# Will this change to a Trainium2 kernel pass its check?

The kernel runs 3 model parts in a row (unet, mamba780, pythia1b) on the 8 cores of one Trainium2 chip. It is written with Tile and Bass and kept as a source tree under src/, which a build step joins into one file. The check builds it, runs it in the instruction-level simulator with the race detector on, and compares the outputs with a reference. The source before the change passes.

## The change

~~~diff
--- a/src/mamba/conv.py
+++ b/src/mamba/conv.py
@@ -1,16 +1,17 @@
 from src.common.kernel import ACT, ALU
 TAPS = (3, 4, 0, 1, 2)
 LEFT = 8
+PLACE = (1, 2, 0, 3, 4)
 def pad(k):
     k.dve.memset(k.sb["uS"][:, :, 0:LEFT], 0.0).then_inc(k.sem("mc.dv"), 1)
 def scale(k, x):
     v = k.dve
     v.wait_ge(k.sem("mn.dv"), 2)
-    v.wait_ge(k.sem("mj.pe"), 2 + x)
+    v.wait_ge(k.sem("mj.pe"), 2 + PLACE[x])
     v.tensor_tensor(k.sb["uS"][:, x, LEFT : LEFT + 384], k.ps[1 + x][:, 0:384], k.sb["Rb"][:], ALU.mult).then_inc(k.sem("mc.dv"), 1)
 def taps(k, x):
     pe, s = k.pe, k.sb
-    pe.wait_ge(k.sem("mc.dv"), 2 + x)
+    pe.wait_ge(k.sem("mc.dv"), 2 + PLACE[x])
     for j in range(4):
         at = LEFT - 3 + j
         mm = pe.matmul(k.ps[1 + x][:, 0:384], s["dg"][:, 4 * TAPS[x] + j], s["uS"][:, x, at : at + 384], start=(j == 0), stop=(j == 3))
--- a/src/mamba/decay.py
+++ b/src/mamba/decay.py
@@ -21,6 +21,10 @@
     v.wait_ge(dv, 3)
     na = s["na"][:].unsqueeze(1).to_broadcast([128, 3, 6])
     v.scalar_tensor_tensor(blocks(s["da"][:]), blocks(s["dt"][:]), -1.0, na, ALU.mult, ALU.mult).then_inc(dv, 1)
+    v.wait_ge(dv, 4)
+    v.tensor_copy(s["dah"][:], s["da"][:]).then_inc(dv, 1)
+    v.wait_ge(dv, 5)
+    v.tensor_tensor(s["dal"][:], s["da"][:], s["dah"][:], ALU.subtract).then_inc(dv, 1)
 def cumulate(k, bank):
     s, pe, v, a, dv, ac = k.sb, k.pe, k.dve, k.act, k.sem("md.dv"), k.sem("md.ac")
     pe.wait_ge(dv, 4)
@@ -29,28 +33,28 @@
     v.wait_ge(k.sem("md.pe"), 1)
     v.tensor_scalar(s["nrl"][:], bank[:, 0:18], -1.0, None, ALU.mult).then_inc(dv, 1)
     v.tensor_copy(s["tot"][:], bank[:, 18:36]).then_inc(dv, 1)
-    v.wait_ge(dv, 6)
+    v.wait_ge(dv, 8)
     v.tensor_tensor(s["de"][:], s["tot"][:], s["nrl"][:], ALU.add).then_inc(dv, 1)
-    a.wait_ge(dv, 7)
+    a.wait_ge(dv, 9)
     a.activation(s["er"][:], s["nrl"][:], ACT.Exp, scale=-1.0).then_inc(ac, 1)
     a.activation(s["de"][:], s["de"][:], ACT.Exp).then_inc(ac, 1)
     a.activation(s["et"][:], s["tot"][:], ACT.Exp).then_inc(ac, 1)
-def fades(k, ring):
+def fades(k, g, bank):
     s, pe, a, fp, fa = k.sb, k.pe, k.act, k.sem("mf.pe"), k.sem("mf.ac")
-    for g in range(5):
-        n = 4 if g < 4 else 2
-        bank = ring[g % 2]
-        if g == 0:
-            pe.wait_ge(k.sem("md.dv"), 7)
-        elif g >= 2:
-            pe.wait_ge(fa, 4 * (g - 1))
-        pe.matmul(bank[:, 0 : 128 * n], s["eye_bf"][:], s["mask4"][:, 0 : 128 * n], start=True, stop=False)
-        for i in range(n):
-            q = 4 * g + i
-            mm = pe.matmul(bank[:, 128 * i : 128 * i + 128], s["da"][:, q : q + 1].to_broadcast([128, 128]), s["tri"][:], start=False, stop=(i == n - 1))
-        mm.then_inc(fp, 1)
-        a.wait_ge(fp, g + 1)
-        for i in range(n):
-            q = 4 * g + i
-            a.activation(s["E"][:, q], bank[:, 128 * i : 128 * i + 128], ACT.Exp, bias=s["nrl"][:, q : q + 1]).then_inc(fa, 1)
+    n = 4 if g < 4 else 2
+    if g == 0:
+        pe.wait_ge(k.sem("md.dv"), 9)
+    elif g >= 2:
+        pe.wait_ge(fa, 4 * (g - 1))
+    pe.matmul(bank[:, 0 : 128 * n], s["eye_bf"][:], s["mask4"][:, 0 : 128 * n], start=True, stop=False)
+    for i in range(n):
+        q = 4 * g + i
+        for term in ("dah", "dal"):
+            mm = pe.matmul(bank[:, 128 * i : 128 * i + 128], s[term][:, q : q + 1].to_broadcast([128, 128]), s["tri_bf"][:], start=False,
+                           stop=(i == n - 1 and term == "dal"))
+    mm.then_inc(fp, 1)
+    a.wait_ge(fp, g + 1)
+    for i in range(n):
+        q = 4 * g + i
+        a.activation(s["E"][:, q], bank[:, 128 * i : 128 * i + 128], ACT.Exp, bias=s["nrl"][:, q : q + 1]).then_inc(fa, 1)
 
--- a/src/mamba/gate.py
+++ b/src/mamba/gate.py
@@ -5,7 +5,7 @@
     k.act.activation(k.sb["sz"][:, c], bank[:, 0:MINE], ACT.Silu, scale=k.sb["rst"][:, c : c + 1]).then_inc(k.sem("mg.ac"), 1)
 def gate(k, c, bank):
     s, v, a = k.sb, k.dve, k.act
-    v.wait_ge(k.sem("ms.pe"), 8 - c)
+    v.wait_ge(k.sem("ms.pe"), 10 - 2 * c)
     v.wait_ge(k.sem("mg.ac"), 3 - c)
     y = bank[:, 0:MINE]
     if c:
@@ -26,17 +26,19 @@
         mm = pe.transpose(b[:, 128 * m : 128 * m + 128], s["mg"][:, c, 128 * m : 128 * m + 128], s["eye_bf"][:])
     mm.then_inc(k.sem("mg.pe"), 1)
     v.wait_ge(k.sem("mg.pe"), n)
-    for lo, hi in ((104, 128), (0, 104)) if c == 2 else ((0, 128),):
-        gain = s["gcol"][:, 14:17].unsqueeze(2).to_broadcast([128, 3, hi - lo])
-        src = b[:, 0:384].rearrange("p (m t) -> p m t", m=3)[:, :, lo:hi]
-        v.tensor_tensor(s["gT"][:, :, 128 * c + lo : 128 * c + hi], src, gain, ALU.mult).then_inc(k.sem("mg.t"), 1)
+    src = b[:, 0:384].rearrange("p (m t) -> p m t", m=3)
+    gain = s["gcol"][:, 14:17].unsqueeze(2)
+    if c == 2:
+        v.tensor_tensor(s["gT24"][:], src[:, :, 104:128], gain.to_broadcast([128, 3, 24]), ALU.mult).then_inc(k.sem("mg.t"), 1)
+    v.tensor_tensor(s["gT"][:, :, 128 * c : 128 * c + 128], src, gain.to_broadcast([128, 3, 128]), ALU.mult).then_inc(k.sem("mg.t"), 1)
 def send24(k):
     s, p = k.sb, k.pool
     how = dict(remote_sem=k.sem("mg.r24"), local_sem=k.sem("mg.l"))
     p.wait_ge(k.sem("mg.sq"), 1)
     p.remote_dma_broadcast_einops(s["ssg24"][:].unsqueeze(2), s["ssq"][104:128, 2:3], repeat="R p i -> S p R i", **how)
     p.wait_ge(k.sem("mg.t"), 1)
-    p.remote_dma_broadcast_einops(s["G24"][:], s["gT"][:, :, 360:384], repeat="R p m t -> S p (R m) t", **how)
+    dst = s["G24"][:].rearrange("p (r m) t -> p r (m t)", r=8)
+    p.remote_dma_broadcast_einops(dst, s["gT24"][:].rearrange("p m t -> p (m t)"), repeat="R p f -> S p R f", **how)
 def send(k):
     s, p = k.sb, k.pool
     how = dict(remote_sem=k.sem("mg.r"), local_sem=k.sem("mg.l"))
--- a/src/mamba/norm.py
+++ b/src/mamba/norm.py
@@ -2,17 +2,15 @@
 from src.common.kernel import ACT, ALU
 from src.mamba.config import CH, CHUNKS, EPS
 GATHER = 4
-SPLIT = (("mn.sqp", range(0, 2)), ("mn.sqd", range(2, 6)), ("mn.sqa", range(6, 10)))
+SPLIT = (("mn.sqd", range(0, 6)), ("mn.sqa", range(6, 10)))
 def squares(k):
     y, sq = k.sb["yT"], k.sb["sq"]
-    for eng in (k.pool, k.dve, k.act):
+    for eng in (k.dve, k.act):
         for piece, value in (("A", 48), ("F", 96), ("B", 48)):
             eng.wait_ge(arrival(k, GATHER, piece), value)
     for ch in SPLIT[0][1]:
-        k.pool.tensor_tensor(sq[:, ch], y[:, ch], y[:, ch], ALU.mult).then_inc(k.sem("mn.sqp"), 1)
+        k.dve.tensor_tensor(sq[:, ch], y[:, ch], y[:, ch], ALU.mult).then_inc(k.sem("mn.sqd"), 1)
     for ch in SPLIT[1][1]:
-        k.dve.tensor_tensor(sq[:, ch], y[:, ch], y[:, ch], ALU.mult).then_inc(k.sem("mn.sqd"), 1)
-    for ch in SPLIT[2][1]:
         k.act.activation(sq[:, ch], y[:, ch], ACT.Square).then_inc(k.sem("mn.sqa"), 1)
 def sums(k, bank):
     s, pe, v, tp, dv = k.sb, k.pe, k.dve, k.sem("mn.pe"), k.sem("mn.dv")
--- a/src/mamba/plan.py
+++ b/src/mamba/plan.py
@@ -6,6 +6,7 @@
 KC = CHUNKS + EXTRA
 PLAN = pack("CONST", 4096, [("tri", (P, 128), F32), ("ones_f", (P, 128), F32), ("mask4", (P, 512), BF), ("mask_f", (P, 512), F32)])
 PLAN += pack("MW", 0, [("win", (P, KC, WIDTH), BF)])
+PLAN += pack("CONST", 1632, [("tri_bf", (P, 128), BF), ("dah", (P, 18), BF), ("dal", (P, 18), BF)])
 PLAN += pack("MO", 0, [("wom", (P, 24, OUT), BF)])
 PLAN += pack("UG", 0, [("G", (P, 24, 384), BF)])
 PLAN += pack("UA", 6400, [
@@ -16,7 +17,7 @@
     ("link", (P, 384), BF), ("put2", (P, 2, 128), BF), ("y1a", (P, 3, OUT_A), BF), ("y1b", (P, 3, OUT_B), BF), ("xb", (P, 3, OUT_B), BF),
     ("G24", (P, 24, 24), BF), ("ssg24", (24, 8), F32), ("y24", (24, OUT), BF), ("x24", (24, OUT), BF)])
 PLAN += pack("MA", 0, [("sq", (P, CHUNKS, 384), BF)])
-PLAN += pack("MA", 0, [("sz", (P, 3, MINE), BF), ("mg", (P, 3, MINE), BF), ("gT", (P, 3, 384), BF), ("sqj", (P, MINE), BF)])
+PLAN += pack("MA", 0, [("sz", (P, 3, MINE), BF), ("mg", (P, 3, MINE), BF), ("gT", (P, 3, 384), BF), ("gT24", (P, 3, 24), BF), ("sqj", (P, MINE), BF)])
 PLAN += pack("MA", 7680, [("Rb", (P, 384), F32), ("uS", (P, 5, 392), BF), ("valT", (P, 3, 384), BF), ("putT", (P, 384), BF), ("getT", (P, 384), BF)])
 PLAN += pack("MA", 16992, [
     ("dg", (P, 20, 128), BF), ("dskip", (P, 3, 128), BF), ("mvrow", (17, 128), BF), ("trow", (4, 640), BF), ("brow3", (1, 18), BF),
--- a/src/mamba/prep.py
+++ b/src/mamba/prep.py
@@ -41,6 +41,7 @@
     v.memset(s["wcol"][:, 0:1], 2.0)
     v.memset(s["wcol"][0:96, 1:2], 2.0)
     v.memset(s["wcol"][0:16, 8:10], 2.0)
+    v.tensor_copy(s["tri_bf"][:], s["tri"][:])
     v.tensor_copy(s["sel"][:], s["selx"][:]).then_inc(dv, 1)
 def diagonals(k):
     s, v = k.sb, k.dve
--- a/src/mamba/ssd.py
+++ b/src/mamba/ssd.py
@@ -4,10 +4,24 @@
     return ap.rearrange("p (h e) -> p h e", h=HEADS)
 def over(col, c, n):
     return col[:, HEADS * c : HEADS * c + HEADS].unsqueeze(2).to_broadcast([128, HEADS, n])
+def link(k, bank):
+    s, pe, a, v = k.sb, k.pe, k.act, k.dve
+    pe.wait_ge(k.sem("mc.ac"), 2)
+    for c in range(3):
+        t = slice(128 * c, 128 * c + 128)
+        mm = pe.matmul(bank[:, t], s["putT"][:, t], s["getT"][:, t])
+    mm.then_inc(k.sem("ms.pe"), 1)
+    a.wait_ge(k.sem("ms.pe"), 1)
+    a.copy(s["link"][:], bank[:, 0:384]).then_inc(k.sem("ms.ac"), 1)
+    v.wait_ge(k.sem("ms.ac"), 1)
+    for c in range(3):
+        v.wait_ge(k.sem("mf.ac"), 6 * c + 6)
+        e = s["E"][:, 6 * c : 6 * c + 6]
+        v.tensor_tensor(e, e, s["link"][:, 128 * c : 128 * c + 128].unsqueeze(1).to_broadcast([128, HEADS, 128]), ALU.mult).then_inc(k.sem("ms.dv"), 1)
 def turn(k):
-    s, pe, sp, ac = k.sb, k.pe, k.sem("ms.pe"), k.sem("mc.ac")
+    s, pe, sp = k.sb, k.pe, k.sem("ms.pe")
     b4, b5, eye = k.ps[4][:].bitcast(BF), k.ps[5][:].bitcast(BF), s["eye_bf"]
-    pe.wait_ge(ac, 5)
+    pe.wait_ge(k.sem("mc.ac"), 5)
     for c in range(3):
         for m in range(3):
             dst = (b4[:, 512 * c : 512 * c + 384] if c < 2 else b5[:, 0:384])[:, 128 * m : 128 * m + 128]
@@ -17,36 +31,23 @@
     for c in range(2):
         mm = pe.transpose(b5[:, 512 + 128 * c : 640 + 128 * c], s["putT"][:, 128 * c : 128 * c + 128], eye[:])
     mm.then_inc(sp, 1)
-    for c in range(3):
-        t = slice(128 * c, 128 * c + 128)
-        mm = pe.matmul(k.ps[3][:, t], s["putT"][:, t], s["getT"][:, t])
-    mm.then_inc(sp, 1)
 def values(k):
-    s, v, a, sp, dv, ac = k.sb, k.dve, k.act, k.sem("ms.pe"), k.sem("ms.dv"), k.sem("ms.ac")
+    s, v, a, sp, dv = k.sb, k.dve, k.act, k.sem("ms.pe"), k.sem("ms.dv")
     b4, b5 = k.ps[4][:].bitcast(BF), k.ps[5][:].bitcast(BF)
-    v.wait_ge(k.sem("md.dv"), 3)
-    for c in range(3):
-        v.wait_ge(sp, 1 if c < 2 else 2)
-        src = b4[:, 512 * c : 512 * c + 384] if c < 2 else b5[:, 0:384]
-        v.tensor_tensor(heads(s["vald"][:, c]), heads(src), over(s["dt"], c, HEAD), ALU.mult).then_inc(dv, 1)
+    a.wait_ge(sp, 3)
+    a.copy(s["put2"][:].rearrange("p c n -> p (c n)"), b5[:, 512:768]).then_inc(k.sem("ms.ac"), 1)
+    v.wait_ge(sp, 2)
+    for c in range(2):
+        v.tensor_tensor(heads(s["vald"][:, c]), heads(b4[:, 512 * c : 512 * c + 384]), over(s["dt"], c, HEAD), ALU.mult).then_inc(dv, 1)
     v.wait_ge(k.sem("md.ac"), 7)
     for c in range(2):
-        v.wait_ge(dv, c + 1)
+        v.wait_ge(dv, 4 + c)
         v.tensor_tensor(heads(s["vald2"][:, c]), heads(s["vald"][:, c]), over(s["de"], c, HEAD), ALU.mult).then_inc(dv, 1)
-    a.wait_ge(sp, 3)
-    a.copy(s["link"][:], k.ps[3][:, 0:384]).then_inc(ac, 1)
-    a.wait_ge(dv, 3)
-    a.copy(s["put2"][:].rearrange("p c n -> p (c n)"), b5[:, 512:768]).then_inc(ac, 1)
-def mask(k, c):
-    s, v = k.sb, k.dve
-    v.wait_ge(k.sem("mf.ac"), 6 * c + 6)
-    v.wait_ge(k.sem("ms.ac"), 1)
-    e = s["E"][:, 6 * c : 6 * c + 6]
-    link = s["link"][:, 128 * c : 128 * c + 128].unsqueeze(1).to_broadcast([128, HEADS, 128])
-    v.tensor_tensor(e, e, link, ALU.mult).then_inc(k.sem("ms.dv"), 1)
+    v.wait_ge(k.sem("ms.ac"), 2)
+    v.tensor_tensor(heads(s["vald"][:, 2]), heads(b5[:, 0:384]), over(s["dt"], 2, HEAD), ALU.mult).then_inc(dv, 1)
 def states(k, bank1, bank2):
     s, pe, v, sp, dv = k.sb, k.pe, k.dve, k.sem("ms.pe"), k.sem("ms.dv")
-    pe.wait_ge(dv, 5)
+    pe.wait_ge(dv, 7)
     pe.wait_ge(k.sem("ms.ac"), 2)
     for c, bank in enumerate((bank1, bank2)):
         pe.matmul(bank[:, 0:MINE], s["put2"][:, c], s["vald2"][:, c]).then_inc(sp, 1)
@@ -58,17 +59,20 @@
     v.tensor_tensor(s["S2"][:], s["Rb"][:], bank2[:, 0:MINE], ALU.add).then_inc(dv, 1)
 def inside(k, c, bank):
     s, pe = k.sb, k.pe
-    pe.wait_ge(k.sem("ms.dv"), 8 - c)
+    pe.wait_ge(k.sem("ms.dv"), 8)
     for m in range(3):
         pe.matmul(bank[:, 128 * m : 128 * m + 128], s["valT"][:, m, 128 * c : 128 * c + 128], s["dskip"][:, m], start=(m == 0), stop=False, skip_group_check=True)
     for h in range(HEADS):
         mm = pe.matmul(bank[:, HEAD * h : HEAD * h + HEAD], s["E"][:, 6 * c + h], s["vald"][:, c, HEAD * h : HEAD * h + HEAD],
                        start=False, stop=(h == HEADS - 1), skip_group_check=True)
     mm.then_inc(k.sem("ms.pe"), 1)
+def carried_pe(k, c, bank):
+    k.pe.wait_ge(k.sem("ms.dv"), 11)
+    k.pe.matmul(bank[:, 0:MINE], k.sb["getT"][:, 128 * c : 128 * c + 128], k.sb["S2" if c == 2 else "S1"][:]).then_inc(k.sem("ms.pe"), 1)
+def carried_dve(k, c, bank):
+    k.dve.wait_ge(k.sem("ms.pe"), 11 - 2 * c)
+    k.dve.tensor_tensor(heads(k.sb["ysum"][:, c - 1]), heads(bank[:, 0:MINE]), over(k.sb["er"], c, HEAD), ALU.mult).then_inc(k.sem("ms.dv"), 1)
 def carried(k, c, bank):
-    s, pe, v, n = k.sb, k.pe, k.dve, 3 - c
-    pe.wait_ge(k.sem("ms.dv"), 11)
-    pe.matmul(bank[:, 0:MINE], s["getT"][:, 128 * c : 128 * c + 128], s["S2" if c == 2 else "S1"][:]).then_inc(k.sem("ms.pe"), 1)
-    v.wait_ge(k.sem("ms.pe"), 8 + n)
-    v.tensor_tensor(heads(s["ysum"][:, c - 1]), heads(bank[:, 0:MINE]), over(s["er"], c, HEAD), ALU.mult).then_inc(k.sem("ms.dv"), 1)
+    carried_pe(k, c, bank)
+    carried_dve(k, c, bank)
 
--- a/src/schedule.py
+++ b/src/schedule.py
@@ -52,54 +52,63 @@
     proj.begin(k)
     got = output.send_rows(k, y0)
     proj.dt(k, b[0])
+    proj.channels(k, b[3], 384)
+    norm.sums(k, b[7])
     for x in range(2):
         proj.channels(k, b[1 + x], 768 + 128 * x)
-    norm.sums(k, b[7])
-    proj.channels(k, b[3], 384)
     norm.spread(k, b[6])
     decay.steps(k, b[0])
     m_conv.pad(k)
+    m_conv.scale(k, 2)
+    decay.cumulate(k, b[0])
     for x in range(2):
         m_conv.scale(k, x)
-    decay.cumulate(k, b[0])
-    for m in (1, 2):
+    for g, m in ((0, 1), (1, 2)):
+        decay.fades(k, g, (b[7], b[0])[g % 2])
         proj.channels(k, b[3 + m], 384 + 128 * m)
-    for x in (2, 3, 4):
+    for x in (3, 4):
         m_conv.scale(k, x)
-    decay.fades(k, (b[7], b[0]))
+    for g, tiles in ((2, (0, 1)), (3, (2,)), (4, (3, 4))):
+        decay.fades(k, g, (b[7], b[0])[g % 2])
+        for x in tiles:
+            m_conv.taps(k, x)
     load_table(k, SILU)
     for x in range(5):
-        m_conv.taps(k, x)
         m_conv.activate(k, x)
-    for i, bank, sem, value in ((2, b[6], "mn.dv", 2), (1, b[1], "mc.ac", 1), (0, b[2], "mc.ac", 2)):
-        proj.gate(k, bank, i, sem, value)
-    k.pe.wait_ge(k.sem("mf.ac"), 18)
-    m_output.residual24(k, b[7])
-    m_output.residual(k, b[0])
+    proj.gate(k, b[6], 2, "mn.dv", 2)
+    ssd.link(k, b[7])
+    ssd.turn(k)
+    proj.gate(k, b[1], 1, "mc.ac", 1)
+    m_output.residual24(k, b[0])
+    m_output.residual(k, b[3])
+    weights = pythia.last(k)
+    ssd.values(k)
+    proj.gate(k, b[2], 0, "mc.ac", 2)
     k.sp.wait_ge(k.sem("mo.xp"), 1)
-    stream.issue(k, pythia.L_PO, pythia.last(k))
-    ssd.turn(k)
-    ssd.values(k)
-    for c in (2, 1, 0):
-        ssd.mask(k, c)
+    k.sp.wait_ge(k.sem("mj.pe"), 9)
+    stream.issue(k, pythia.L_PO, weights[0:2])
+    gate.silu(k, 2, b[6])
     ssd.states(k, b[7], b[0])
-    for i, bank in ((2, b[6]), (1, b[1]), (0, b[2])):
+    for i, bank in ((1, b[1]), (0, b[2])):
         gate.silu(k, i, bank)
     ssd.inside(k, 2, b[4])
     ssd.carried(k, 2, b[7])
     gate.gate(k, 2, b[4])
     ssd.inside(k, 1, b[5])
-    ssd.carried(k, 1, b[0])
+    ssd.carried_pe(k, 1, b[0])
     ssd.inside(k, 0, b[3])
     gate.turn(k, 2, b[6])
+    ssd.carried_dve(k, 1, b[0])
     gate.send24(k)
     for c, bank, out in ((1, b[5], b[1]), (0, b[3], b[2])):
         gate.gate(k, c, bank)
         gate.turn(k, c, out)
-    gate.send(k)
     k.pe.wait_ge(k.sem("mg.out"), 1)
     m_output.last24(k, b[4])
     m_output.hand_over(k)
+    gate.send(k)
+    k.sp.wait_ge(k.sem("mo.r"), 32)
+    stream.issue(k, pythia.L_DN1, weights[2:])
     k.sp.wait_ge(k.sem("un.own"), 16)
     on_rank0_wait(k, "un.rows", got)
 def pythia_layer(k, y1):
~~~

## Review

The diff reorders the Mamba layer in src/schedule.py, moves PSUM bank uses and delays gate.send and the last weight streams. The old schedule with its imports and neighbours: which banks, streams and waits stand around the changed hunk?

~~~text
$ cat -n src/schedule.py | sed -n '1,80p'
1	from src.common import arena, stream
2	from src.common.exchange import PIECES, arrival, on_rank0_wait, sends_done
3	from src.common.kernel import BF
4	from src.common.tables import EXP, GELU, SILU, load_table
5	from src.mamba import conv as m_conv, decay, gate, norm, output as m_output, plan as mamba, prep, proj, ssd
6	from src.pythia import attention as p_attention, ffn, norm as p_norm, output as p_output, plan as pythia, prep as p_prep, qkv as p_qkv
7	from src.unet import attention, conv, load, output, plan as unet
8	def after_gather(k, n):
9	    k.sp.wait_ge(arrival(k, n, "B"), 16 * (n // 2 + 1))
10	def unet_layer(k):
11	    load.dmas(k)
12	    weights = unet.loads(k)
13	    stream.issue(k, 0, weights[0 : unet.L_Q])
14	    load.turn(k)
15	    prep.columns_begin(k)
16	    conv.block1(k)
17	    load.vectors(k)
18	    prep.dmas(k)
19	    p_prep.dmas(k)
20	    conv.convolve1(k)
21	    after_gather(k, 0)
22	    stream.issue(k, unet.L_Q, weights[unet.L_Q :])
23	    stream.issue(k, pythia.L_KP, pythia.early(k))
24	    conv.block2(k)
25	    prep.columns(k, k.ps[7])
26	    prep.diagonals(k)
27	    k.pe.wait_ge(k.sem("un.h"), 2)
28	    p_prep.columns(k, k.ps[1])
29	    after_gather(k, 1)
30	    stream.issue(k, mamba.FIRST, mamba.loads(k))
31	    conv.convolve2(k)
32	    conv.block3(k)
33	    prep.gains(k, range(0, 5))
34	    k.pe.wait_ge(k.sem("pp.dv"), 1)
35	    p_prep.keys(k, (k.ps[0], k.ps[1]))
36	    k.pe.wait_ge(k.sem("pk.ac"), 6)
37	    after_gather(k, 2)
38	    stream.issue(k, mamba.L_O, mamba.output_loads(k))
39	    stream.issue(k, pythia.L_Q, pythia.resident(k))
40	    attention.run(k)
41	    conv.send(k, 3, "gB", 256)
42	    prep.gains(k, range(5, 10))
43	    prep.repeats(k)
44	    output.project(k)
45	def mamba_layer(k, y0):
46	    b = k.ps
47	    after_gather(k, 4)
48	    stream.issue(k, pythia.L_UP0, pythia.up(k, 0))
49	    stream.issue(k, pythia.L_UP1, pythia.up(k, 1))
50	    output.turn_rows(k)
51	    norm.squares(k)
52	    proj.begin(k)
53	    got = output.send_rows(k, y0)
54	    proj.dt(k, b[0])
55	    for x in range(2):
56	        proj.channels(k, b[1 + x], 768 + 128 * x)
57	    norm.sums(k, b[7])
58	    proj.channels(k, b[3], 384)
59	    norm.spread(k, b[6])
60	    decay.steps(k, b[0])
61	    m_conv.pad(k)
62	    for x in range(2):
63	        m_conv.scale(k, x)
64	    decay.cumulate(k, b[0])
65	    for m in (1, 2):
66	        proj.channels(k, b[3 + m], 384 + 128 * m)
67	    for x in (2, 3, 4):
68	        m_conv.scale(k, x)
69	    decay.fades(k, (b[7], b[0]))
70	    load_table(k, SILU)
71	    for x in range(5):
72	        m_conv.taps(k, x)
73	        m_conv.activate(k, x)
74	    for i, bank, sem, value in ((2, b[6], "mn.dv", 2), (1, b[1], "mc.ac", 1), (0, b[2], "mc.ac", 2)):
75	        proj.gate(k, bank, i, sem, value)
76	    k.pe.wait_ge(k.sem("mf.ac"), 18)
77	    m_output.residual24(k, b[7])
78	    m_output.residual(k, b[0])
79	    k.sp.wait_ge(k.sem("mo.xp"), 1)
80	    stream.issue(k, pythia.L_PO, pythia.last(k))
~~~

The lines show banks k.ps[0] to k.ps[7] reused by hand and pythia.last issued in one piece behind mo.xp at line 80. The diff adds tri_bf, dah, dal at CONST 1632 and gT24 in MA. From the hunk of src/mamba/plan.py: which offsets do these tiles take, and which neighbours stand there?

~~~text
$ cat -n src/mamba/plan.py | sed -n '1,70p'
1	from concourse import bass
2	from src.common.arena import pack
3	from src.common.kernel import BF, F32, P
4	from src.mamba.config import BC, CHUNKS, DT, EXTRA, MINE, OUT, OUT_A, OUT_B, U, WIDTH, Z
5	from src.unet.plan import LOADS as UNET_LOADS
6	KC = CHUNKS + EXTRA
7	PLAN = pack("CONST", 4096, [("tri", (P, 128), F32), ("ones_f", (P, 128), F32), ("mask4", (P, 512), BF), ("mask_f", (P, 512), F32)])
8	PLAN += pack("MW", 0, [("win", (P, KC, WIDTH), BF)])
9	PLAN += pack("MO", 0, [("wom", (P, 24, OUT), BF)])
10	PLAN += pack("UG", 0, [("G", (P, 24, 384), BF)])
11	PLAN += pack("UA", 6400, [
12	    ("E", (P, 18, 128), BF), ("vald", (P, 3, MINE), BF), ("vald2", (P, 2, MINE), BF), ("S1", (P, MINE), BF), ("S2", (P, MINE), BF),
13	    ("ysum", (P, 2, MINE), F32)])
14	PLAN += pack("UA", 19456, [("wcol", (P, 10), BF), ("sel", (P, 4, OUT_B), BF)])
15	PLAN += pack("UG", 18432, [
16	    ("link", (P, 384), BF), ("put2", (P, 2, 128), BF), ("y1a", (P, 3, OUT_A), BF), ("y1b", (P, 3, OUT_B), BF), ("xb", (P, 3, OUT_B), BF),
17	    ("G24", (P, 24, 24), BF), ("ssg24", (24, 8), F32), ("y24", (24, OUT), BF), ("x24", (24, OUT), BF)])
18	PLAN += pack("MA", 0, [("sq", (P, CHUNKS, 384), BF)])
19	PLAN += pack("MA", 0, [("sz", (P, 3, MINE), BF), ("mg", (P, 3, MINE), BF), ("gT", (P, 3, 384), BF), ("sqj", (P, MINE), BF)])
20	PLAN += pack("MA", 7680, [("Rb", (P, 384), F32), ("uS", (P, 5, 392), BF), ("valT", (P, 3, 384), BF), ("putT", (P, 384), BF), ("getT", (P, 384), BF)])
21	PLAN += pack("MA", 16992, [
22	    ("dg", (P, 20, 128), BF), ("dskip", (P, 3, 128), BF), ("mvrow", (17, 128), BF), ("trow", (4, 640), BF), ("brow3", (1, 18), BF),
23	    ("gcol", (P, 17), F32), ("tapc", (P, 20), F32), ("b18", (P, 18), F32), ("skc", (P, 3), F32), ("rst", (P, 3), F32),
24	    ("dx", (P, 18), F32), ("dl", (P, 18), F32), ("dt", (P, 18), F32), ("da", (P, 18), F32), ("na", (P, 6), F32), ("nrl", (P, 18), F32),
25	    ("tot", (P, 18), F32), ("er", (P, 18), F32), ("de", (P, 18), F32), ("et", (P, 18), F32), ("ssq", (P, 3), F32),
26	    ("ssg", (P, 8, 3), F32), ("rs", (P, 3), F32), ("rs24", (24, 1), F32), ("selx", (P, 4, OUT_B), F32)])
27	EARLY = UNET_LOADS
28	FIRST = EARLY + 1
29	L_Z, L_ZX, L_U, L_UX, L_BC, L_BCX, L_DT, L_DTX, L_O = range(FIRST, FIRST + 9)
30	LOADS = FIRST + 9
31	def _rows(dst, src):
32	    by = src.rearrange("(r q) n -> r q n", q=160)
33	    return [(dst[:, 0:8], src.rearrange("(r q) n -> q r n", q=160)[0:128])] + [(dst[:, 8 + h], by[:, 128 + h : 160 : 2]) for h in range(2)]
34	def _extra(dst, src):
35	    last = src[1408:1440].rearrange("(c h) n -> c h n", h=2)
36	    return [(dst[:, 10], src[1280:1408]), (dst[0:96, 11], src[1440:1536]), (dst[0:16, 12:14], last)]
37	def loads(k):
38	    win, w = k.sb["win"], {x: k.ins[f"mamba780_w_{x}"] for x in ("z", "u", "dt")}
39	    mine = w["u"][:, bass.ds(k.rank(k.sp) * MINE, MINE)]
40	    out = []
41	    for at, n, src in ((Z, MINE, w["z"]), (U, MINE, mine), (BC, 256, w["u"][:, 3072:3328]), (DT, 6, w["dt"])):
42	        out += [_rows(win[:, :, at : at + n], src[0:1280]), _extra(win[:, :, at : at + n], src)]
43	    return out
44	def output_loads(k):
45	    w, rank = k.sb["wom"], k.rank(k.sp)
46	    by = k.ins["mamba780_w_o"].rearrange("(k p) n -> p k n", p=128)
47	    a, b = by[:, :, bass.ds(rank * OUT_A, OUT_A)], by[:, :, bass.ds(rank * OUT_B + 1280, OUT_B)]
48	    return [[(w[:, 0:12, 0:OUT_A], a[:, 0:12]), (w[:, 12:24, 0:OUT_A], a[:, 12:24]), (w[:, :, OUT_A:OUT], b)]]
49	def vectors(k):
50	    s, ins = k.sb, {x: k.ins[f"mamba780_{x}"] for x in ("g_a", "taps", "dt_bias", "a_log", "skip", "g_o")}
51	    g, r = ins["g_a"], s["mvrow"]
52	    by = g[0:1280].rearrange("(r q) -> r q", q=160)
53	    out = [(r[0:8, :], by[:, 0:128], False)]
54	    out += [(r[8 + h : 9 + h, :].rearrange("o (r c) -> o r c", r=8), by[:, 128 + h : 160 : 2].unsqueeze(0), True) for h in range(2)]
55	    out += [(r[10:11, :], g[1280:1408].unsqueeze(0), False), (r[11:12, 0:96], g[1440:1536].unsqueeze(0), False)]
56	    out += [(r[12 + h : 13 + h, 0:16], g[1408 + h : 1440 : 2].unsqueeze(0), True) for h in range(2)]
57	    out += [(r[14:17, :], ins["g_o"].rearrange("(m p) -> m p", p=128), False)]
58	    mine = ins["taps"][:, bass.ds(k.rank(k.act) * MINE, MINE)]
59	    out += [(s["trow"][:, 0:384], mine, False), (s["trow"][:, 384:640], ins["taps"][:, 3072:3328], False)]
60	    return out + [(s["brow3"][:, 6 * i : 6 * i + 6], ins[x].unsqueeze(0), False) for i, x in enumerate(("dt_bias", "a_log", "skip"))]
~~~

The region names CONST, MW, MO, UG, UA and MA stand in the hunk of src/mamba/plan.py. Where is pack defined and called over the whole of src/, and which other plans place tiles in CONST or MA?

~~~text
$ grep -rnE 'def pack|pack\(|"CONST"|"MA"' src
src/mamba/plan.py:7:PLAN = pack("CONST", 4096, [("tri", (P, 128), F32), ("ones_f", (P, 128), F32), ("mask4", (P, 512), BF), ("mask_f", (P, 512), F32)])
src/mamba/plan.py:8:PLAN += pack("MW", 0, [("win", (P, KC, WIDTH), BF)])
src/mamba/plan.py:9:PLAN += pack("MO", 0, [("wom", (P, 24, OUT), BF)])
src/mamba/plan.py:10:PLAN += pack("UG", 0, [("G", (P, 24, 384), BF)])
src/mamba/plan.py:11:PLAN += pack("UA", 6400, [
src/mamba/plan.py:14:PLAN += pack("UA", 19456, [("wcol", (P, 10), BF), ("sel", (P, 4, OUT_B), BF)])
src/mamba/plan.py:15:PLAN += pack("UG", 18432, [
src/mamba/plan.py:18:PLAN += pack("MA", 0, [("sq", (P, CHUNKS, 384), BF)])
src/mamba/plan.py:19:PLAN += pack("MA", 0, [("sz", (P, 3, MINE), BF), ("mg", (P, 3, MINE), BF), ("gT", (P, 3, 384), BF), ("sqj", (P, MINE), BF)])
src/mamba/plan.py:20:PLAN += pack("MA", 7680, [("Rb", (P, 384), F32), ("uS", (P, 5, 392), BF), ("valT", (P, 3, 384), BF), ("putT", (P, 384), BF), ("getT", (P, 384), BF)])
src/mamba/plan.py:21:PLAN += pack("MA", 16992, [
src/pythia/plan.py:5:PLAN = pack("PK", 0, [("kT", (P, 2, TOK, 128), BF), ("pwq", (P, CHUNKS, HEAD), BF), ("pwk", (P, CHUNKS, HEAD), BF), ("pwv", (P, CHUNKS, HEAD), BF),
src/pythia/plan.py:7:PLAN += pack("MA", 0, [("kp", (P, TOK, HEAD), BF)])
src/pythia/plan.py:8:PLAN += pack("UW", 0, [("wup", (P, CHUNKS, 128 * UP), BF)])
src/pythia/plan.py:10:PLAN += pack("SPARE", 4352, [("prow", (NROWS, 128), BF), ("bvrow", (1, HEAD), BF), ("pcol", (P, NROWS), F32), ("rot", (64, 64), BF)])
src/pythia/plan.py:11:PLAN += pack("UA", 2560, [("xrow", (TOK, 128 * OWN), BF)])
src/pythia/plan.py:12:PLAN += pack("UA", 6400, [
src/pythia/plan.py:17:PLAN += pack("MA", 7680, [("rv", (P, 8, 2 * TOK), F32), ("y2row", (TOK, 2048), BF), ("po", (P, CHUNKS, TOK), F32), ("ysl", (P, 2, TOK), F32),
src/common/arena.py:10:def pack(region, byte, tensors):
src/unet/plan.py:5:    ("eye", (P, 128), F32, "CONST", 0),
src/unet/plan.py:6:    ("groups", (P, 512), BF, "CONST", 512),
src/unet/plan.py:8:    ("eye_bf", (P, 128), BF, "CONST", 2560),
src/unet/plan.py:9:    ("ones_bf", (P, 128), BF, "CONST", 2816),
src/unet/plan.py:31:    ("gn_hi", (P, 4), BF, "CONST", 1536),
src/unet/plan.py:32:    ("gn_lo", (P, 4), BF, "CONST", 1568),
src/unet/plan.py:33:    ("gn_ms", (P, 2), F32, "CONST", 1600),
src/unet/plan.py:50:    ("inv64", (P, 128), BF, "CONST", 3072),
src/unet/plan.py:51:    ("neghalf", (P, 128), F32, "CONST", 3456),
src/unet/plan.py:53:    ("ptc", (P, 4, 512), BF, "MA", 12288),
~~~

The plan places sz, mg and gT at MA 0, 2304 and 4608, 2304 bytes each, so gT24 begins at 6912 and moves sqj (768 bytes) towards Rb at 7680. The grep names src/unet/plan.py for CONST and src/common/arena.py:10 for pack. From there: who lies around CONST 1632?

~~~text
$ cat -n src/unet/plan.py | sed -n '1,60p'
1	from concourse import bass
2	from src.common.kernel import BF, F32, P
3	from src.unet.config import CHUNKS, MINE, PITCH
4	PLAN = [
5	    ("eye", (P, 128), F32, "CONST", 0),
6	    ("groups", (P, 512), BF, "CONST", 512),
7	    ("groups_f", (P, 512), F32, "UA", 14944),
8	    ("eye_bf", (P, 128), BF, "CONST", 2560),
9	    ("ones_bf", (P, 128), BF, "CONST", 2816),
10	    ("wc1", (P, CHUNKS, 3, MINE), BF, "UW", 0),
11	    ("wc2", (P, CHUNKS, 3, MINE), BF, "UW", 9600),
12	    ("wq", (P, CHUNKS, 192), BF, "UW", 19200),
13	    ("wk", (P, CHUNKS, 192), BF, "UW", 23040),
14	    ("wv", (P, CHUNKS, MINE), BF, "UW", 26880),
15	    ("wo", (P, CHUNKS, MINE), BF, "UW", 30080),
16	    ("gA", (P, CHUNKS, PITCH), BF, "UG", 0),
17	    ("gB", (P, CHUNKS, PITCH), BF, "UG", 11520),
18	    ("xt", (P, 4, MINE), BF, "UA", 0),
19	    ("x0", (P, 512), BF, "UA", 1280),
20	    ("x1", (P, 128), BF, "UA", 2304),
21	    ("xn0", (P, 512), F32, "UA", 2560),
22	    ("xn1", (P, 128), F32, "UA", 4608),
23	    ("h0", (P, 512), BF, "UA", 5120),
24	    ("h1", (P, 128), BF, "UA", 6144),
25	    ("vrow", (16, MINE), BF, "UA", 6400),
26	    ("vrow4", (16, 128), BF, "UA", 6720),
27	    ("vec", (P, 11, 2), F32, "UA", 6976),
28	    ("gn_st", (P, 12), F32, "UA", 7072),
29	    ("gn_mv", (P, 4), F32, "UA", 7136),
30	    ("gn_gm", (P, 4), F32, "UA", 7168),
31	    ("gn_hi", (P, 4), BF, "CONST", 1536),
32	    ("gn_lo", (P, 4), BF, "CONST", 1568),
33	    ("gn_ms", (P, 2), F32, "CONST", 1600),
34	    ("gn_sc", (P, 2), F32, "UA", 7200),
35	    ("gn_bi", (P, 2), F32, "UA", 7232),
36	    ("brow", (4, 128), BF, "UA", 7264),
37	    ("brv", (1, MINE), BF, "UA", 7520),
38	    ("bcol", (P, 4), F32, "UA", 7840),
39	    ("bvb", (P, MINE), F32, "UA", 7872),
40	    ("q0", (P, 512), BF, "UA", 8512),
41	    ("k0", (P, 512), BF, "UA", 9536),
42	    ("qs", (P, 256), BF, "UA", 10560),
43	    ("ks", (P, 512), BF, "UA", 11072),
44	    ("v0", (P, 4, MINE), BF, "UA", 12096),
45	    ("negm", (P, 3, 4), BF, "UA", 13376),
46	    ("mrow", (P, 512), BF, "UA", 13408),
47	    ("mrowc", (P, 256), BF, "UA", 14432),
48	    ("rec0", (P, 512), F32, "UA", 14944),
49	    ("rec1", (P, 128), F32, "UA", 16992),
50	    ("inv64", (P, 128), BF, "CONST", 3072),
51	    ("neghalf", (P, 128), F32, "CONST", 3456),
52	    ("pt", (P, 2, 4, 512), BF, "UG", 0),
53	    ("ptc", (P, 4, 512), BF, "MA", 12288),
54	    ("yT", (P, CHUNKS, 384), BF, "YT", 0),
55	]
56	L_C1, L_C2, L_Q, L_QS, L_K, L_KS, L_V, L_VS, L_O = 0, 3, 6, 7, 8, 9, 10, 11, 12
57	LOADS = 13
58	def _rows(dst, src):
59	    by = src.rearrange("(r q) n -> r q n", q=160)
60	    return [(dst[:, 0:8], src.rearrange("(r q) n -> q r n", q=160)[0:128])] + [(dst[:, 8 + h], by[:, 128 + h : 160 : 2]) for h in range(2)]
~~~

From the grep result src/common/arena.py:10 defines pack. How does pack round the size of each tensor, and does the arena forbid overlapping tiles or let them share bytes?

~~~text
$ cat -n src/common/arena.py | sed -n '1,60p'
1	from contextlib import contextmanager
2	from src.common.kernel import BF, F32, P
3	BASE, END = 16512, 229344
4	SIZES = dict(CONST=8192, UW=33280, UG=23040, UA=19968, MO=9216, PK=49152, MA=27648, MW=28928, YT=7680, SPARE=5600)
5	START, _at = {}, BASE
6	for _name, _size in SIZES.items():
7	    START[_name] = _at
8	    _at += _size
9	assert _at <= END, _at
10	def pack(region, byte, tensors):
11	    rows = []
12	    for name, shape, dtype in tensors:
13	        size = 2 if dtype == BF else 4
14	        for n in shape[1:]:
15	            size *= n
16	        rows.append((name, shape, dtype, region, byte))
17	        byte += (size + 31) // 32 * 32
18	    assert byte <= SIZES[region], (region, name, byte)
19	    return rows
20	def place(k, plan):
21	    for name, shape, dtype, region, byte in plan:
22	        k.sb[name] = k.nc.alloc_sbuf_tensor_at(name, list(shape), dtype, offset=START[region] + byte)
23	def banks(k):
24	    for i in range(8):
25	        k.ps[i] = k.nc.alloc_psum_tensor(f"bank{i}", [P, 512], F32)
26	@contextmanager
27	def section(k, name, dram=()):
28	    k.sb.touched, k.ps.touched, done = frozenset(), frozenset(), {}
29	    with k.tc.tile_critical(name=name, done=done):
30	        yield
31	        fins = {k.sem(f"{name}.{e}"): eng for e, eng in (("pe", k.pe), ("act", k.act), ("dve", k.dve), ("pool", k.pool), ("sp", k.sp))}
32	        tiles = [t[:] for t in (*(k.sb[n] for n in sorted(k.sb.touched)), *(k.ps[i] for i in sorted(k.ps.touched)), *dram)]
33	        for fin, eng in fins.items():
34	            eng.nop().then_inc(fin, 1)
35	            done[(fin, 1)] = tiles
~~~

The hunk of src/mamba/gate.py adds gT24 and changes the ms.pe wait of gate and the source of send24's second broadcast. The old gate.py: where is sqj written, on which engine, and which waits stand on mg.t, mg.sq and mg.out?

~~~text
$ cat -n src/mamba/gate.py | sed -n '1,60p'
1	from src.common.kernel import ACT, ALU, BF
2	from src.mamba.config import MINE
3	def silu(k, c, bank):
4	    k.act.wait_ge(k.sem("mj.pe"), 9 - c)
5	    k.act.activation(k.sb["sz"][:, c], bank[:, 0:MINE], ACT.Silu, scale=k.sb["rst"][:, c : c + 1]).then_inc(k.sem("mg.ac"), 1)
6	def gate(k, c, bank):
7	    s, v, a = k.sb, k.dve, k.act
8	    v.wait_ge(k.sem("ms.pe"), 8 - c)
9	    v.wait_ge(k.sem("mg.ac"), 3 - c)
10	    y = bank[:, 0:MINE]
11	    if c:
12	        v.wait_ge(k.sem("ms.dv"), 14 - c)
13	        v.tensor_tensor(s["ysum"][:, c - 1], y, s["ysum"][:, c - 1], ALU.add).then_inc(k.sem("mg.dv"), 1)
14	        v.wait_ge(k.sem("mg.dv"), 3 - c)
15	        y = s["ysum"][:, c - 1]
16	    v.tensor_tensor(s["mg"][:, c], y, s["sz"][:, c], ALU.mult).then_inc(k.sem("mg.out"), 1)
17	    a.wait_ge(k.sem("mg.out"), 3 - c)
18	    if c < 2:
19	        a.wait_ge(k.sem("mg.sq"), 2 - c)
20	    a.activation(s["sqj"][:], s["mg"][:, c], ACT.Square, accum_out=s["ssq"][:, c : c + 1]).then_inc(k.sem("mg.sq"), 1)
21	def turn(k, c, bank):
22	    s, pe, v, n = k.sb, k.pe, k.dve, 3 - c
23	    b = bank[:].bitcast(BF)
24	    pe.wait_ge(k.sem("mg.out"), n)
25	    for m in range(3):
26	        mm = pe.transpose(b[:, 128 * m : 128 * m + 128], s["mg"][:, c, 128 * m : 128 * m + 128], s["eye_bf"][:])
27	    mm.then_inc(k.sem("mg.pe"), 1)
28	    v.wait_ge(k.sem("mg.pe"), n)
29	    for lo, hi in ((104, 128), (0, 104)) if c == 2 else ((0, 128),):
30	        gain = s["gcol"][:, 14:17].unsqueeze(2).to_broadcast([128, 3, hi - lo])
31	        src = b[:, 0:384].rearrange("p (m t) -> p m t", m=3)[:, :, lo:hi]
32	        v.tensor_tensor(s["gT"][:, :, 128 * c + lo : 128 * c + hi], src, gain, ALU.mult).then_inc(k.sem("mg.t"), 1)
33	def send24(k):
34	    s, p = k.sb, k.pool
35	    how = dict(remote_sem=k.sem("mg.r24"), local_sem=k.sem("mg.l"))
36	    p.wait_ge(k.sem("mg.sq"), 1)
37	    p.remote_dma_broadcast_einops(s["ssg24"][:].unsqueeze(2), s["ssq"][104:128, 2:3], repeat="R p i -> S p R i", **how)
38	    p.wait_ge(k.sem("mg.t"), 1)
39	    p.remote_dma_broadcast_einops(s["G24"][:], s["gT"][:, :, 360:384], repeat="R p m t -> S p (R m) t", **how)
40	def send(k):
41	    s, p = k.sb, k.pool
42	    how = dict(remote_sem=k.sem("mg.r"), local_sem=k.sem("mg.l"))
43	    p.wait_ge(k.sem("mg.t"), 4)
44	    p.wait_ge(k.sem("mg.sq"), 3)
45	    p.remote_dma_broadcast_einops(s["ssg"][:], s["ssq"][:], repeat="R p i -> S p R i", **how)
46	    p.remote_dma_broadcast_einops(s["G"][:], s["gT"][:], repeat="R p m t -> S p (R m) t", **how)
~~~

By pack at src/common/arena.py:17 sqj now takes MA 7072 to 7840 and covers 160 bytes of Rb from 7680, while tri_bf, dah and dal end at CONST 2016, before eye_bf at 2560. The diff changes waits on mj.pe in conv.scale and adds mj.pe 9. Which proj function raises mj.pe, and with what guard on its bank?

~~~text
$ cat -n src/mamba/proj.py | sed -n '1,60p'
1	from src.common.exchange import arrival
2	from src.mamba.config import CHUNKS, DT, MINE, WIDTH, Z
3	from src.mamba.norm import GATHER
4	def begin(k):
5	    for piece, value in (("A", 48), ("F", 96), ("B", 48)):
6	        k.pe.wait_ge(arrival(k, GATHER, piece), value)
7	    k.pe.wait_ge(k.sem("mp.w"), 14)
8	    k.pe.wait_ge(k.sem("un.y"), 4)
9	def dt(k, bank):
10	    s, pe = k.sb, k.pe
11	    for i in range(3):
12	        for ch in range(CHUNKS):
13	            mm = pe.matmul(bank[:, 6 * i : 6 * i + 6], s["yT"][:, ch, 128 * i : 128 * i + 128], s["win"][:, ch, DT:WIDTH], start=(ch == 0), stop=(ch == 9))
14	    mm.then_inc(k.sem("mj.pe"), 1)
15	def channels(k, bank, first):
16	    for ch in range(CHUNKS):
17	        mm = k.pe.matmul(bank[:, 0:384], k.sb["win"][:, ch, first : first + 128], k.sb["yT"][:, ch], start=(ch == 0), stop=(ch == 9))
18	    mm.then_inc(k.sem("mj.pe"), 1)
19	def gate(k, bank, i, sem, value):
20	    k.pe.wait_ge(k.sem(sem), value)
21	    for ch in range(CHUNKS):
22	        mm = k.pe.matmul(bank[:, 0:384], k.sb["yT"][:, ch, 128 * i : 128 * i + 128], k.sb["win"][:, ch, Z : Z + MINE], start=(ch == 0), stop=(ch == 9))
23	    mm.then_inc(k.sem("mj.pe"), 1)
~~~

The diff moves residual24 to b[0] and residual to b[3], drops the wait on mf.ac 18, and holds weights[2:] behind mo.r 32. In src/mamba/output.py, named in the hunk of src/schedule.py: what do the residuals wait for, who evacuates the banks, and who raises mo.xp and mo.r?

~~~text
$ cat -n src/mamba/output.py | sed -n '1,80p'
1	from src.common.exchange import to_rank0
2	from src.common.kernel import ALU, AXIS, BF
3	from src.common.stream import RING, TURN, ring
4	from src.mamba.config import EPS, INNER, OUT, OUT_A, OUT_B
5	from src.mamba.plan import L_O
6	PICK = (0, 1, 8, 9)
7	def residual(k, bank):
8	    s, pe = k.sb, k.pe
9	    for c in range(3):
10	        for i, ch in enumerate(PICK):
11	            mm = pe.matmul(bank[:, OUT_B * c : OUT_B * c + OUT_B], s["yT"][:, ch, 128 * c : 128 * c + 128], s["sel"][:, i], start=(i == 0), stop=(i == 3))
12	    mm.then_inc(k.sem("mo.xp"), 1)
13	    k.dve.wait_ge(k.sem("mo.xp"), 1)
14	    k.dve.tensor_copy(s["xb"][:].rearrange("p c n -> p (c n)"), bank[:, 0 : 3 * OUT_B]).then_inc(k.sem("mo.x"), 1)
15	def residual24(k, bank):
16	    s, pe, b, eye = k.sb, k.pe, bank[:].bitcast(BF), k.sb["eye_bf"]
17	    pe.transpose(b[0:24, 0:128], s["x0"][:, 360:384], eye[:])
18	    pe.transpose(b[0:24, 128:160], s["x1"][64:96, 104:128], eye[64:96, 64:96])
19	    for i, ch in enumerate(PICK):
20	        mm = pe.matmul(bank[0:24, 128 : 128 + OUT_B], s["yT"][:, ch, 360:384], s["sel"][:, i], start=(i == 0), stop=(i == 3))
21	    mm.then_inc(k.sem("mo.pe24"), 1)
22	    v = k.dve
23	    v.wait_ge(k.sem("mo.pe24"), 1)
24	    v.tensor_copy(s["x24"][:, 0:OUT_A], b[0:24, 0:OUT_A])
25	    v.tensor_copy(s["x24"][:, OUT_A:OUT], bank[0:24, 128 : 128 + OUT_B]).then_inc(k.sem("mo.dv24"), 1)
26	def scale(k, out, sums, dv, value, pool):
27	    v = k.dve
28	    v.tensor_reduce(out, sums, AXIS.X, ALU.add).then_inc(dv, 1)
29	    v.wait_ge(dv, value - 1)
30	    v.tensor_scalar(out, out, 1.0 / INNER, EPS, ALU.mult, ALU.add).then_inc(dv, 1)
31	    k.pool.wait_ge(dv, value)
32	    k.pool.tensor_tensor(out, out, k.sb["neghalf"][0 : out.shape[0], 0:1], ALU.pow).then_inc(pool, 1)
33	def last24(k, bank):
34	    s, pe, v = k.sb, k.pe, k.dve
35	    pe.wait_ge(ring(k, L_O), TURN * (L_O // RING + 1))
36	    pe.wait_ge(k.sem("mg.r24"), 32)
37	    for kk in range(24):
38	        mm = pe.matmul(bank[0:24, 0:OUT], s["G24"][:, kk], s["wom"][:, kk], start=(kk == 0), stop=(kk == 23))
39	    mm.then_inc(k.sem("mo.pe24"), 1)
40	    v.wait_ge(k.sem("mg.r24"), 32)
41	    scale(k, s["rs24"][:], s["ssg24"][:], k.sem("mo.dv24"), 3, k.sem("mo.pool24"))
42	    v.wait_ge(k.sem("mo.pool24"), 1)
43	    v.wait_ge(k.sem("mo.pe24"), 2)
44	    v.scalar_tensor_tensor(s["y24"][:], bank[0:24, 0:OUT], s["rs24"][:], s["x24"][:], ALU.mult, ALU.add).then_inc(k.sem("mo.dv24"), 1)
45	def hand_over(k):
46	    p, x, y = k.pool, k.sb["xrow"], k.sb["y24"]
47	    p.wait_ge(k.sem("mo.dv24"), 4)
48	    how = dict(remote_sem=k.sem("mo.r"), local_sem=k.sem("mg.l"), repeat="R p c -> S p (R c)")
49	    p.remote_dma_broadcast_einops(x[:, 0 : 8 * OUT_A], y[:, 0:OUT_A], **how)
50	    p.remote_dma_broadcast_einops(x[:, 8 * OUT_A :], y[:, OUT_A:OUT], **how)
51	def project(k, c, bank):
52	    s, pe, v, n = k.sb, k.pe, k.dve, 3 - c
53	    pe.wait_ge(k.sem("mg.r"), 32)
54	    for kk in range(24):
55	        mm = pe.matmul(bank[:, 0:OUT], s["G"][:, kk, 128 * c : 128 * c + 128], s["wom"][:, kk], start=(kk == 0), stop=(kk == 23))
56	    mm.then_inc(k.sem("mo.pe"), 1)
57	    v.wait_ge(k.sem("mg.r"), 32)
58	    rs = s["rs"][:, c : c + 1]
59	    scale(k, rs, s["ssg"][:, :, c], k.sem("mo.dv"), 2 * n, k.sem("mo.pool"))
60	    v.wait_ge(k.sem("mo.x"), 1)
61	    v.wait_ge(k.sem("mo.pool"), n)
62	    v.wait_ge(k.sem("mo.pe"), n)
63	    v.scalar_tensor_tensor(s["y1a"][:, c], bank[:, 0:OUT_A], rs, s["xt"][:, c], ALU.mult, ALU.add)
64	    v.scalar_tensor_tensor(s["y1b"][:, c], bank[:, OUT_A:OUT], rs, s["xb"][:, c], ALU.mult, ALU.add).then_inc(k.sem("mo.y"), 1)
65	def rows(k, dram):
66	    a, b = k.sb["y1a"][:], k.sb["y1b"][:]
67	    out = dram.rearrange("(i p) c -> p i c", p=128)
68	    first = 8 * OUT_A
69	    def moves(r):
70	        return [(out[:, :, OUT_A * r : OUT_A * r + OUT_A], a), (out[:, :, first + OUT_B * r : first + OUT_B * r + OUT_B], b)]
71	    k.pool.wait_ge(k.sem("mo.y"), 3)
72	    k.sp.wait_ge(k.sem("mo.y"), 3)
73	    for dst, src in moves(0):
74	        k.sp.dma_start(out=dst, in_=src).then_inc(k.sem("mo.own"), 16)
75	    return to_rank0(k, moves, "mo.rows")
~~~

The grep showed that src/pythia/plan.py places tiles in MA, UW and UA, and the diff splits pythia.last into weights[0:2] and weights[2:]. Which loads does last return, which region does each fill, and what stands at L_PO and L_DN1?

~~~text
$ cat -n src/pythia/plan.py | sed -n '1,70p'
1	from src.common.arena import pack
2	from src.common.kernel import BF, F32, P
3	from src.mamba.plan import EARLY, LOADS as MAMBA_LOADS
4	from src.pythia.config import CHUNKS, HEAD, NROWS, OWN, TOK, UP
5	PLAN = pack("PK", 0, [("kT", (P, 2, TOK, 128), BF), ("pwq", (P, CHUNKS, HEAD), BF), ("pwk", (P, CHUNKS, HEAD), BF), ("pwv", (P, CHUNKS, HEAD), BF),
6	                      ("vp", (P, TOK, HEAD), BF)])
7	PLAN += pack("MA", 0, [("kp", (P, TOK, HEAD), BF)])
8	PLAN += pack("UW", 0, [("wup", (P, CHUNKS, 128 * UP), BF)])
9	PLAN += [("wdown", (P, UP, 2048), BF, "MW", 0), ("pwo", (P, 2, 2048), BF, "MW", 32768)]
10	PLAN += pack("SPARE", 4352, [("prow", (NROWS, 128), BF), ("bvrow", (1, HEAD), BF), ("pcol", (P, NROWS), F32), ("rot", (64, 64), BF)])
11	PLAN += pack("UA", 2560, [("xrow", (TOK, 128 * OWN), BF)])
12	PLAN += pack("UA", 6400, [
13	    ("xh", (TOK, 128 * OWN), BF), ("xhT", (P, OWN, TOK), BF), ("xT", (P, CHUNKS, TOK), BF), ("ha", (P, CHUNKS, TOK), BF), ("hm", (P, CHUNKS, TOK), BF),
14	    ("pt1", (P, CHUNKS, TOK), F32), ("pt2", (P, CHUNKS, TOK), F32), ("qk", (P, 2, 2, TOK), BF), ("prod", (P, 2, TOK), F32), ("vn", (TOK, HEAD), BF),
15	    ("sS", (P, TOK), F32), ("pe1", (TOK, 129), F32), ("pn", (TOK, 130), BF), ("pT", (P, TOK), BF), ("dg24", (TOK, TOK), BF), ("mixT", (P, 2, TOK), BF),
16	    ("upb", (P, UP, TOK), F32), ("hid", (P, UP, TOK), BF), ("eye8", (P, 128), BF)])
17	PLAN += pack("MA", 7680, [("rv", (P, 8, 2 * TOK), F32), ("y2row", (TOK, 2048), BF), ("po", (P, CHUNKS, TOK), F32), ("ysl", (P, 2, TOK), F32),
18	                          ("y2s", (TOK, HEAD), BF), ("lnst", (TOK, 24), F32), ("lnmv", (TOK, 2), F32), ("lnr", (TOK, 1), F32), ("smx", (TOK, 4), F32)])
19	L_KP = EARLY
20	L_Q, L_K, L_V, L_VP, L_UP0, L_UP1, L_PO, L_DN0, L_DN1 = range(MAMBA_LOADS, MAMBA_LOADS + 9)
21	def _thirds(dst, src, cuts):
22	    return [(dst[:, a:b], src[:, a:b]) for a, b in zip(cuts, cuts[1:])]
23	def _rows(x):
24	    return x.rearrange("(k p) n -> p k n", p=128)
25	def early(k):
26	    past = k.ins["pythia1b_k_past"].rearrange("b o s e -> s (b o) e")
27	    return [_thirds(k.sb["kp"], past, (0, 8, 16, 24))]
28	def resident(k):
29	    out = [_thirds(k.sb[f"pw{x}"], _rows(k.ins[f"pythia1b_w_{x}"]), (0, 6, 11, 16)) for x in "qkv"]
30	    return out + [_thirds(k.sb["vp"], k.ins["pythia1b_v_past"].rearrange("b o s e -> s (b o) e"), (0, 8, 16, 24))]
31	def up(k, half):
32	    cuts = (0, 3, 6, 8) if half == 0 else (8, 11, 14, 16)
33	    return [_thirds(k.sb["wup"], _rows(k.ins["pythia1b_w_up"]), cuts)]
34	def last(k):
35	    o, dn = _rows(k.ins["pythia1b_w_o"]), _rows(k.ins["pythia1b_w_down"])
36	    w = k.sb["pwo"]
37	    out = [[(w[:, 0], o[:, 0]), (w[:, 1, 0:1024], o[:, 1, 0:1024]), (w[:, 1, 1024:2048], o[:, 1, 1024:2048])]]
38	    return out + [_thirds(k.sb["wdown"], dn, cuts) for cuts in ((0, 2, 3, 4), (4, 6, 7, 8))]
~~~

src/pythia/plan.py:9 puts wdown and pwo over MW and YT; pwo and wdown[0:4] wait for mo.xp and mj.pe 9 (dt 1, channels 5, gates 3), after which no listed proj matmul reads win or yT. Lines 17 to 18 put rv at MA 7680, under moved sqj. Does the pythia layer, which writes rv, run before gate.send and project?

~~~text
$ cat -n src/schedule.py | sed -n '80,158p'
80	    stream.issue(k, pythia.L_PO, pythia.last(k))
81	    ssd.turn(k)
82	    ssd.values(k)
83	    for c in (2, 1, 0):
84	        ssd.mask(k, c)
85	    ssd.states(k, b[7], b[0])
86	    for i, bank in ((2, b[6]), (1, b[1]), (0, b[2])):
87	        gate.silu(k, i, bank)
88	    ssd.inside(k, 2, b[4])
89	    ssd.carried(k, 2, b[7])
90	    gate.gate(k, 2, b[4])
91	    ssd.inside(k, 1, b[5])
92	    ssd.carried(k, 1, b[0])
93	    ssd.inside(k, 0, b[3])
94	    gate.turn(k, 2, b[6])
95	    gate.send24(k)
96	    for c, bank, out in ((1, b[5], b[1]), (0, b[3], b[2])):
97	        gate.gate(k, c, bank)
98	        gate.turn(k, c, out)
99	    gate.send(k)
100	    k.pe.wait_ge(k.sem("mg.out"), 1)
101	    m_output.last24(k, b[4])
102	    m_output.hand_over(k)
103	    k.sp.wait_ge(k.sem("un.own"), 16)
104	    on_rank0_wait(k, "un.rows", got)
105	def pythia_layer(k, y1):
106	    b = k.ps
107	    p_output.begin(k)
108	    p_norm.statistics(k)
109	    p_norm.turn(k, b[0], b[3])
110	    p_norm.affine(k)
111	    p_qkv.project(k, (b[1], b[2]), b[6])
112	    p_qkv.finish(k, (b[1], b[2]), b[6], b[0])
113	    load_table(k, EXP)
114	    p_attention.scores(k, b[3], b[5])
115	    ffn.up(k, b[4])
116	    p_attention.softmax(k, b[5])
117	    load_table(k, GELU)
118	    ffn.gelu(k, b[4])
119	    p_attention.mix(k, b[1], b[2])
120	    p_output.partial(k, b[7])
121	    for c, bank in ((2, b[4]), (1, b[5]), (0, b[3])):
122	        k.pe.wait_ge(k.sem("pf.dv"), 1)
123	        m_output.project(k, c, bank)
124	    got = m_output.rows(k, y1)
125	    p_output.send(k, b[7])
126	    on_rank0_wait(k, "mo.rows", got)
127	    k.sp.wait_ge(k.sem("mo.own"), 32)
128	def store(k, i, rows):
129	    with k.tc.If(k.nc.sync.partition_id() == 0):
130	        k.nc.sync.dma_start(out=k.outs[i], in_=rows[:, :])
131	def run(k):
132	    arena.place(k, unet.PLAN)
133	    arena.place(k, mamba.PLAN)
134	    arena.place(k, pythia.PLAN)
135	    arena.banks(k)
136	    y0 = k.nc.dram_tensor("y0_rows", [512, 1280], BF)
137	    y1 = k.nc.dram_tensor("y1_rows", [384, 1536], BF)
138	    with arena.section(k, "unet"):
139	        unet_layer(k)
140	    with arena.section(k, "mamba", [y0]):
141	        mamba_layer(k, y0)
142	    store(k, 0, y0)
143	    with arena.section(k, "pythia", [y1]):
144	        pythia_layer(k, y1)
145	    store(k, 1, y1)
146	    with arena.section(k, "rows"):
147	        p_output.reduce(k, k.ps[6])
148	        k.pool.wait_ge(k.sem("po.y"), 16)
149	        k.pool.wait_ge(k.sem("agl"), PIECES * 5)
150	        k.pool.wait_ge(k.sem("mg.l"), 16 * 8)
151	        sends_done(k, 3)
152	    k.nc.sync.dma_start(out=k.outs[2], in_=k.sb["y2row"][:])
~~~

Open after src/mamba/gate.py, output.py and the diff: who else counts on md.dv, mn.sqp, mn.sqd, mo.r and mg.l, who reads tri, and how rv is reached. The grep over src takes these names from the hunks and from the rv line of src/pythia/plan.py.

~~~text
$ grep -rnE '"md\.dv"|mn\.sq|SPLIT|"mo\.r"|"mg\.l"|\["tri"\]|"rv"|def issue|TURN|mo\.xp|"pa\.r|"mp\.dv"' src
src/mamba/norm.py:5:SPLIT = (("mn.sqp", range(0, 2)), ("mn.sqd", range(2, 6)), ("mn.sqa", range(6, 10)))
src/mamba/norm.py:11:    for ch in SPLIT[0][1]:
src/mamba/norm.py:12:        k.pool.tensor_tensor(sq[:, ch], y[:, ch], y[:, ch], ALU.mult).then_inc(k.sem("mn.sqp"), 1)
src/mamba/norm.py:13:    for ch in SPLIT[1][1]:
src/mamba/norm.py:14:        k.dve.tensor_tensor(sq[:, ch], y[:, ch], y[:, ch], ALU.mult).then_inc(k.sem("mn.sqd"), 1)
src/mamba/norm.py:15:    for ch in SPLIT[2][1]:
src/mamba/norm.py:16:        k.act.activation(sq[:, ch], y[:, ch], ACT.Square).then_inc(k.sem("mn.sqa"), 1)
src/mamba/norm.py:19:    for name, chunks in SPLIT:
src/mamba/output.py:3:from src.common.stream import RING, TURN, ring
src/mamba/output.py:12:    mm.then_inc(k.sem("mo.xp"), 1)
src/mamba/output.py:13:    k.dve.wait_ge(k.sem("mo.xp"), 1)
src/mamba/output.py:35:    pe.wait_ge(ring(k, L_O), TURN * (L_O // RING + 1))
src/mamba/output.py:48:    how = dict(remote_sem=k.sem("mo.r"), local_sem=k.sem("mg.l"), repeat="R p c -> S p (R c)")
src/mamba/decay.py:5:    s, v, a, dv, ac = k.sb, k.dve, k.act, k.sem("md.dv"), k.sem("md.ac")
src/mamba/decay.py:6:    a.wait_ge(k.sem("mp.dv"), 5)
src/mamba/decay.py:25:    s, pe, v, a, dv, ac = k.sb, k.pe, k.dve, k.act, k.sem("md.dv"), k.sem("md.ac")
src/mamba/decay.py:27:    pe.matmul(bank[:, 0:18], s["tri"][:], s["da"][:])
src/mamba/decay.py:44:            pe.wait_ge(k.sem("md.dv"), 7)
src/mamba/decay.py:50:            mm = pe.matmul(bank[:, 128 * i : 128 * i + 128], s["da"][:, q : q + 1].to_broadcast([128, 128]), s["tri"][:], start=False, stop=(i == n - 1))
src/mamba/gate.py:35:    how = dict(remote_sem=k.sem("mg.r24"), local_sem=k.sem("mg.l"))
src/mamba/gate.py:42:    how = dict(remote_sem=k.sem("mg.r"), local_sem=k.sem("mg.l"))
src/mamba/ssd.py:27:    v.wait_ge(k.sem("md.dv"), 3)
src/mamba/prep.py:4:from src.common.stream import RING, TURN, ring
src/mamba/prep.py:10:    k.dve.memset(k.sb["mvrow"][:], 0.0).then_inc(k.sem("mp.dv"), 1)
src/mamba/prep.py:15:    k.act.wait_ge(k.sem("mp.dv"), 1)
src/mamba/prep.py:18:    k.act.dma_start(out=k.sb["tri"][:], in_=table[:, 0:128]).then_inc(ld, 16)
src/mamba/prep.py:24:    s, pe, v, tp, dv = k.sb, k.pe, k.dve, k.sem("mp.pe"), k.sem("mp.dv")
src/mamba/prep.py:47:    v.wait_ge(k.sem("mp.dv"), 7)
src/mamba/prep.py:52:    mm.then_inc(k.sem("mp.dv"), 1)
src/mamba/prep.py:56:        v.wait_ge(ring(k, i), TURN * (i // RING + 1))
src/pythia/norm.py:5:    v.wait_ge(k.sem("mo.r"), 32)
src/pythia/norm.py:19:    for src, bank, sem, value in (("xrow", bank_x, "mo.r", 32), ("xh", bank_h, "pn.dv", 7)):
src/pythia/output.py:2:from src.common.stream import RING, TURN, ring
src/pythia/output.py:15:        pe.wait_ge(ring(k, load), TURN * (load // RING + 1))
src/pythia/output.py:31:    p.remote_dma_broadcast_einops(s["rv"][:], s["po"][:].rearrange("p c t -> p (c t)"), remote_sem=k.sem("po.r"), local_sem=k.sem("mg.l"),
src/pythia/output.py:36:    v.tensor_reduce(s["ysl"][:].rearrange("p m t -> p (m t)"), s["rv"][:].rearrange("p r f -> p f r"), AXIS.X, ALU.add).then_inc(dv, 1)
src/pythia/output.py:47:    p.remote_dma_broadcast_einops(s["y2row"][:], s["y2s"][:], remote_sem=k.sem("po.y"), local_sem=k.sem("mg.l"), repeat="R p c -> S p (R c)")
src/pythia/plan.py:17:PLAN += pack("MA", 7680, [("rv", (P, 8, 2 * TOK), F32), ("y2row", (TOK, 2048), BF), ("po", (P, CHUNKS, TOK), F32), ("ysl", (P, 2, TOK), F32),
src/pythia/attention.py:2:from src.common.stream import RING, TURN, ring
src/pythia/attention.py:45:    pe.wait_ge(ring(k, L_VP), TURN * (L_VP // RING + 1))
(63 lines in all)
~~~

p_output.send follows m_output.rows, whose Pool waits mo.y 3 and so mg.r 32, so rv lands after every sender passed mg.sq 3; the sqj overlap is ordered. src/mamba/prep.py:18 loads tri by DMA from the Activation queue. What does the Vector engine wait for ahead of the new tri_bf copy?

~~~text
$ cat -n src/mamba/prep.py | sed -n '1,62p'
1	from concourse import bass
2	from src.common.consts import repeat_table, second_table
3	from src.common.kernel import ALU, BF
4	from src.common.stream import RING, TURN, ring
5	from src.mamba.config import FOLD, MASK
6	from src.mamba.plan import L_BC, L_BCX, L_DT, L_DTX, L_U, L_UX, L_Z, L_ZX, vectors
7	NVEC = 13
8	def columns_begin(k):
9	    k.dve.memset(k.sb["prow"][:], 0.0)
10	    k.dve.memset(k.sb["mvrow"][:], 0.0).then_inc(k.sem("mp.dv"), 1)
11	def dmas(k):
12	    ld = k.sem("mp.ld")
13	    table = k.nc.inline_tensor(second_table(MASK), name="second_table")
14	    pick = k.nc.inline_tensor(repeat_table().reshape(8 * 128, 128), name="repeat_table")
15	    k.act.wait_ge(k.sem("mp.dv"), 1)
16	    for dst, src, slow in vectors(k):
17	        k.act.dma_start(out=dst, in_=src, allow_slow_non_contiguous=slow).then_inc(ld, 16)
18	    k.act.dma_start(out=k.sb["tri"][:], in_=table[:, 0:128]).then_inc(ld, 16)
19	    k.act.dma_start(out=k.sb["ones_f"][:], in_=table[:, 128:256]).then_inc(ld, 16)
20	    k.act.dma_start(out=k.sb["mask_f"][:], in_=table[:, 256:768]).then_inc(ld, 16)
21	    mine = pick[bass.ds(k.rank(k.act) * 128, 128), :]
22	    k.act.dma_start(out=k.sb["selx"][:].rearrange("p i n -> p (i n)"), in_=mine).then_inc(ld, 16)
23	def columns(k, bank):
24	    s, pe, v, tp, dv = k.sb, k.pe, k.dve, k.sem("mp.pe"), k.sem("mp.dv")
25	    eye, b = s["eye_bf"], bank[:].bitcast(BF)
26	    pe.wait_ge(k.sem("mp.ld"), 16 * (NVEC + 4))
27	    pe.transpose(b[:, 0:17], s["mvrow"][:], eye[0:17, 0:17])
28	    for m in range(5):
29	        pe.transpose(b[:, 32 + 4 * m : 36 + 4 * m], s["trow"][:, 128 * m : 128 * m + 128], eye[0:4, 0:4])
30	    pe.matmul(bank[:, 64:82], s["ones_bf"][0:1, :], s["brow3"][:]).then_inc(tp, 1)
31	    v.memset(s["wcol"][:], 1.0)
32	    v.wait_ge(tp, 1)
33	    v.tensor_copy(s["mask4"][:], s["mask_f"][:]).then_inc(dv, 1)
34	    v.tensor_copy(s["gcol"][:], b[:, 0:17]).then_inc(dv, 1)
35	    v.tensor_copy(s["tapc"][:], b[:, 32:52]).then_inc(dv, 1)
36	    v.tensor_copy(s["b18"][:], bank[:, 64:82]).then_inc(dv, 1)
37	    v.wait_ge(dv, 5)
38	    v.tensor_copy(s["skc"][0:64, :], s["b18"][0:64, 12:18:2])
39	    v.tensor_copy(s["skc"][64:128, :], s["b18"][64:128, 13:18:2]).then_inc(dv, 1)
40	    v.wait_ge(dv, 6)
41	    v.memset(s["wcol"][:, 0:1], 2.0)
42	    v.memset(s["wcol"][0:96, 1:2], 2.0)
43	    v.memset(s["wcol"][0:16, 8:10], 2.0)
44	    v.tensor_copy(s["sel"][:], s["selx"][:]).then_inc(dv, 1)
45	def diagonals(k):
46	    s, v = k.sb, k.dve
47	    v.wait_ge(k.sem("mp.dv"), 7)
48	    for i in range(20):
49	        v.tensor_scalar(s["dg"][:, i], s["eye_bf"][:], s["tapc"][:, i : i + 1], None, ALU.mult)
50	    for m in range(3):
51	        mm = v.tensor_scalar(s["dskip"][:, m], s["eye_bf"][:], s["skc"][:, m : m + 1], None, ALU.mult)
52	    mm.then_inc(k.sem("mp.dv"), 1)
53	def gains(k, chunks):
54	    s, v = k.sb, k.dve
55	    for i in (L_Z, L_ZX, L_U, L_UX, L_BC, L_BCX, L_DT, L_DTX):
56	        v.wait_ge(ring(k, i), TURN * (i // RING + 1))
57	    for ch in chunks:
58	        v.tensor_scalar(s["win"][:, ch], s["win"][:, ch], s["gcol"][:, ch : ch + 1], None, ALU.mult).then_inc(k.sem("mp.w"), 1)
59	def repeats(k):
60	    s, v = k.sb, k.dve
61	    v.wait_ge(k.sem("mp.w"), 10)
62	    for ch, x, rows in FOLD:
~~~

src/mamba/prep.py:26 to 32 orders the tri_bf copy behind the tri load: PE waits for mp.ld, then raises mp.pe, on which the Vector engine waits; the fades wait on a later Vector count. Open, because unread: norm.sums from src/mamba/norm.py:19, the ring rule in stream.issue, conv.activate, and the broadcast's handling of the new G24 view. The question put to the check: does the changed kernel pass?

## Verdict

1. Memory: pack rounds to 32 bytes (arena.py:17). tri_bf, dah and dal end at CONST 2016, below eye_bf at 2560. gT24 moves sqj to MA 7072-7840, over Rb from 7680. sqj is written after mg.out 1, behind the states reads through ms.dv 11 and ms.pe 7. rv also starts at 7680, but p_output.send follows Pool's mo.y 3, hence mg.r 32 and mg.sq 3 on each sender.
2. Weights: wdown and pwo cover MW and YT. mo.xp 1 and mj.pe 9 (1+5+3) follow the residuals and gates; wdown[4:8] waits for mo.r 32.
3. Scale order 2,0,1,3,4 matches PLACE for mj.pe and mc.dv.
4. md.dv: da 4, dah 5, dal 6, nrl 7, tot 8, de 9, as awaited.
5. ms.dv: link 3, vald 5, vald2 7, third vald 8, states 11, carried 12 and 13. ms.pe: link 1, turn 3, states 5, then 6 to 10; gate's 10-2c and carried's 11-2c fit.
6. Banks: b7 and b0 follow the fades through mc.ac, raised later on Activation; b3 follows mc.ac 5; inside on b3 follows the Vector copy of residual.
7. Queues: hand_over needs G24 from send24, not send, so the order closes no cycle.
8. Heaviest risk: the moved sqj and the early weight loads; both are ordered. norm.sums, stream.issue, conv.activate and the G24 view stay open and are weighed as likely harmless.

Forecast: passes.

## The check

~~~text
tile_stack_unet_mamba780_pythia1b.py: 34 modules, 1649 lines
Relative error of output 0 in the simulator: 2.764e-03
Relative error of output 1 in the simulator: 4.465e-03
Relative error of output 2 in the simulator: 5.294e-03
1 passed
~~~

## What the pass rests on

The check passed with relative errors 2.764e-03, 4.465e-03 and 5.294e-03, so no unread part broke the kernel, though the pass names no guard. The new Sync wait on mj.pe 9 in src/schedule.py is removed. Does the kernel still pass when mo.xp 1 is the last PE count awaited ahead of the pwo and wdown[0:4] loads?

In the changed schedule residual, which raises mo.xp, stands on PE before proj.gate(k, b[2], 0, "mc.ac", 2), whose matmuls read yT and win and raise mj.pe to 9. pwo at MW 32768 covers the second half of yT, and wdown[0:4] covers MW 0 to 16384 of win. The wait for mj.pe 9 holds both loads back. Without it the Sync engine issues them after mo.xp 1, and nothing orders their writes with the reads of the last gate projection, so the race detector should report a data race.

~~~diff
--- a/src/schedule.py
+++ b/src/schedule.py
@@ -85,7 +85,6 @@
     ssd.values(k)
     proj.gate(k, b[2], 0, "mc.ac", 2)
     k.sp.wait_ge(k.sem("mo.xp"), 1)
-    k.sp.wait_ge(k.sem("mj.pe"), 9)
     stream.issue(k, pythia.L_PO, weights[0:2])
     gate.silu(k, 2, b[6])
     ssd.states(k, b[7], b[0])
~~~

The report should be a RaceCondition from the race detector, likely between the load of pwo or wdown on the Sync queue and the PE matmuls of gate 0 that read yT or win.

~~~text
tile_stack_unet_mamba780_pythia1b.py: 34 modules, 1648 lines
E   concourse.bass_interp.WorkerRaceCondition: Worker process crashed during simulation: 1 (exit code 1), 2 (exit code 1), 3 (exit code 1), 4 (exit code 1), 5 (exit code 1), 6 (exit code 1), 7 (exit code 1), 8 (exit code 1)
E   Worker 1 raised bass_rust.RaceCondition: Single-core race (core 0)
E   WRITE(timed_kernel/pwo_215) without proper synchronization with prior op READ(timed_kernel/yT_143) which is PE instruction #943, but this WRITE is only synchronized with PE instructions through #937. The current op is SDMA packets on HWDGE queue of SP (qSPDynamicHW) engines 0,1,2,3,4,5,6,7,8,9,10,11,12,13,14,15 (#91 on engine 0).
E   Prior Instruction I-2225 :  PE Matmult out=[dt.float32@bank2_set:[[512, 128], [1, 384]]] in=[dt.bfloat16@timed_kernel/win_148_set+5150:[[14420, 128], [1, 384]], dt.bfloat16@timed_kernel/yT_143_set+1920:[[3840, 128], [1, 128]]] start_tensor_calc=False stop_tensor_calc=False tile_size=(128, 128) tile_position=(0, 0)  layer=timed_kernel
E   Current Instruction I-2232 :  SP DMACopy wait:S[w5]>=144 out=[dt.bfloat16@timed_kernel/pwo_215_set:[[4096, 128], [1, 2048]]] in=[dt.bfloat16@pythia1b_w_o_set:[[2048, 128], [1, 2048]]] queue=qSPDynamicHW mode=Copy oob_is_err=True cce_op=AluOpType.bypass single_packet=False ant_dge_precooked=True  update:S[w5]+=16 layer=timed_kernel
E   Prior READ AP: PhysicalAccessPattern(ap=[[3840, 128], [1, 128]], offset=1920, dtype=dt.bfloat16, dynamic_ap_info=None, memref='timed_kernel/yT_143', memsetref='timed_kernel/yT_143_set', shape_register=None, bass_ap=None)
E   Current WRITE AP: PhysicalAccessPattern(ap=[[4096, 128], [1, 2048]], offset=0, dtype=dt.bfloat16, dynamic_ap_info=None, memref='timed_kernel/pwo_215', memsetref='timed_kernel/pwo_215_set', shape_register=None, bass_ap=None)
E   Shadow view of prior READ:1313
E   Shadow view of current WRITE:1641
E   Prior Instruction Traceback:
E     File "test_sim_stack_unet_mamba780_pythia1b.py", line 1161, in test_tile_stack_unet_mamba780_pythia1b
E       _rtest()
E     File "test_sim_stack_unet_mamba780_pythia1b.py", line 867, in test_tile_stack_unet_mamba780_pythia1b
E       _ret = tile_stack_unet_mamba780_pythia1b_kernel(tc, ins, outs)
E     File "src/main.py:9, in tile_stack_unet_mamba780_pythia1b_kernel
E       schedule__run(common_kernel__Kernel(tc, ins, outs))
E     File "src/schedule.py:149, in schedule__run
E       schedule__mamba_layer(k, y0)
E     File "src/schedule.py:86, in schedule__mamba_layer
E       mamba_proj__gate(k, b[2], 0, "mc.ac", 2)
E     File "src/mamba/proj.py:22, in mamba_proj__gate
E       mm = k.pe.matmul(bank[:, 0:384], k.sb["yT"][:, ch, 128 * i : 128 * i + 128], k.sb["win"][:, ch, mamba_config__Z : mamba_config__Z + mamba_config__MINE], start=(ch == 0), stop=(ch == 9))
E   Current Instruction Traceback:
E     File "test_sim_stack_unet_mamba780_pythia1b.py", line 1161, in test_tile_stack_unet_mamba780_pythia1b
E       _rtest()
E     File "test_sim_stack_unet_mamba780_pythia1b.py", line 867, in test_tile_stack_unet_mamba780_pythia1b
E       _ret = tile_stack_unet_mamba780_pythia1b_kernel(tc, ins, outs)
E     File "src/main.py:9, in tile_stack_unet_mamba780_pythia1b_kernel
E       schedule__run(common_kernel__Kernel(tc, ins, outs))
E     File "src/schedule.py:149, in schedule__run
E       schedule__mamba_layer(k, y0)
E     File "src/schedule.py:88, in schedule__mamba_layer
E       common_stream__issue(k, pythia_plan__L_PO, weights[0:2])
E     File "src/common/stream.py:11, in common_stream__issue
E       k.sp.dma_start(out=dst, in_=src).then_inc(common_stream__ring(k, i), 16)
E   caused by RuntimeError: in instruction I-2232: OpDebugInfo(OpDebugInfoData { op_name: None, tensorizer_id: None, filename: Some("tile_stack_unet_mamba780_pythia1b.py"), lineno: Some(170), bass_funcname: Some("common_stream__issue"), kernel_name: Some("test_tile_stack_unet_mamba780_pythia1b:timed_kernel"), 
E   (The other workers' errors are in this exception's `raised`, and on stderr.)
1 failed
~~~

## Why

src/pythia/plan.py puts pwo at MW 32768, past the 28928 bytes of MW, so it overlies the second half of yT in YT. The changed src/schedule.py puts m_output.residual, which raises mo.xp, before proj.gate for b[2], which still reads yT. The added Sync wait for mj.pe 9 holds weights[0:2] back until that projection ends. With only this wait removed, the run ended in RaceCondition: the pwo write was synchronized with PE instructions only through #937, while the yT read was #943. No run isolates the moved sqj, the new semaphore counts or the mo.r 32 wait. In these versions the pwo load held when it waited for a PE count raised after the last projection's reads of yT, and raced when mo.xp 1, raised before those reads, was the last PE count awaited.

Read before the verdict: src/schedule.py:1-80, src/mamba/plan.py:1-70, src/unet/plan.py:1-60, src/common/arena.py:1-60, src/mamba/gate.py:1-60, src/mamba/proj.py:1-60, src/mamba/output.py:1-80, src/pythia/plan.py:1-70, src/schedule.py:80-158, src/mamba/prep.py:1-62.
